# Will this change to a Trainium2 kernel pass its check?

The kernel runs 3 model parts in a row (opt350, modernb, gemma1b) on the 8 cores of one Trainium2 chip. It is written with Tile and Bass and kept as a source tree under src/, which a build step joins into one file. The check builds it, runs it in the instruction-level simulator with the race detector on, and compares the outputs with a reference. The source before the change passes.

## The change

~~~diff
--- a/src/common/arena.py
+++ b/src/common/arena.py
@@ -1,5 +1,5 @@
 import random
-from dataclasses import dataclass
+from dataclasses import dataclass, replace
 from concourse import bass
 from src.common.base import BF16, F32
 SBUF_BYTES = 196 * 1024
@@ -32,10 +32,18 @@
 def place(bufs, phase_of, limit=SBUF_BYTES, tries=800):
     every, bufs = bufs, [b for b in bufs if not b.over]
     life = {b.name: (phase_of[b.born], phase_of[b.dies]) for b in bufs}
+    assert len(life) == len(bufs), "two buffers have one name"
+    glued = {b.name: [q for q in bufs if q.name in b.over.split()] for b in every if b.over}
     for b in every:
-        if b.over:
-            life[b.over] = (life[b.over][0], phase_of[b.dies])
-    assert len(life) == len(bufs), "two buffers have one name"
+        if not b.over:
+            continue
+        below = glued[b.name]
+        assert len(below) == len(b.over.split()) and b.bytes <= sum(q.bytes for q in below), b.name
+        life[below[0].name] = (min(life[q.name][0] for q in below), phase_of[b.dies])
+        if len(below) > 1:
+            bufs = [q for q in bufs if q not in below]
+            bufs.append(replace(below[0], shape=(1, sum(q.bytes for q in below) // 2), dtype=BF16))
+            life |= {q.name: life[below[0].name] for q in below}
     assert all(lo <= hi for lo, hi in life.values()), [n for n, (lo, hi) in life.items() if lo > hi]
     order = sorted(bufs, key=lambda b: (-b.bytes, life[b.name]))
     best, top = pack(order, life)
@@ -52,7 +60,11 @@
             order, best, top = new, placed, height
     assert top <= limit, f"the plan needs {top} bytes of a partition, {limit} are there; live in each phase: {used}"
     offsets = {b.name: o for b, o in best}
-    return offsets | {b.name: offsets[b.over] for b in every if b.over}, top
+    for name, below in glued.items():
+        for q, next_one in zip(below, below[1:]):
+            offsets[next_one.name] = offsets[q.name] + q.bytes
+        offsets[name] = offsets[below[0].name]
+    return offsets, top
 class Arena:
     def __init__(self, tc, bufs, phase_of):
         self.tc = tc
--- a/src/gemma1b/load.py
+++ b/src/gemma1b/load.py
@@ -16,7 +16,7 @@
     whole = lambda name, source, rows=P: (name, lambda: matrix(ctx.arena(name)[:], ctx.ins[f"gemma1b_{source}"][:, :], rows))
     for name, make in [
         ("g_k", lambda: keys(ctx, "k")), whole("g_wq", "w_q"), ("g_wkv", lambda: kv(ctx)),
-        ("g_v", lambda: keys(ctx, "v")), whole("g_wo", "w_o"), whole("g_wgate", "w_gate"), whole("g_wup", "w_up"), whole("g_wdown", "w_down", FC),
+        ("g_v", lambda: keys(ctx, "v")), whole("g_wgate", "w_gate"), whole("g_wo", "w_o"), whole("g_wdown", "w_down", FC), whole("g_wup", "w_up"),
     ]:
         ctx.stream.later(name, make)
 def load_vectors(ctx):
--- a/src/gemma1b/plan.py
+++ b/src/gemma1b/plan.py
@@ -11,11 +11,11 @@
     Buf("g_v", (128, SEQ, CH, HD), BF16, "g_load_w", "g_mix"),
     Buf("g_wq", (128, KC, 4 * HD), BF16, "g_load_k", "g_qkv"),
     Buf("g_wkv", (128, KC, 2, HD), BF16, "g_load_w", "g_qkv"),
-    Buf("g_wo", (128, 8, D), BF16, "g_load_o", "g_proj"),
-    Buf("g_wgate", (128, KC, FH), BF16, "g_load_d", "g_up"),
-    Buf("g_wup", (128, KC, FH), BF16, "g_load_d", "g_up"),
-    Buf("g_wdown", (FC, 8, D), BF16, "g_load_d", "g_down"),
-    Buf("g_vectors", (128, 3 * HD), BF16, "o_load", "g_qkv"),
+    Buf("g_wgate", (128, KC, FH), BF16, "g_load_o", "g_up", over="g_k"),
+    Buf("g_wo", (128, 8, D), BF16, "g_load_o", "g_proj", over="g_wq"),
+    Buf("g_wdown", (FC, 8, D), BF16, "g_load_d", "g_down", over="m_wq m_wk"),
+    Buf("g_wup", (128, KC, FH), BF16, "g_load_d", "g_up", over="g_kT"),
+    Buf("g_vectors", (128, 3 * HD), BF16, "o_load", "g_rope"),
     Buf("g_gain_rows", (4, D), BF16, "o_load", "o_qkv1"),
     Buf("g_p", (128, 1152), BF16, "g_scores", "g_mix"),
     Buf("g_x", (128, WIDE), BF16, "g_in", "g_proj"),
@@ -23,13 +23,13 @@
     Buf("g_h", (128, WIDE), BF16, "g_in", "g_up"),
     Buf("g_hT", (128, KC, 32), BF16, "g_in", "g_up"),
     Buf("g_junk", (128, WIDE), BF16, "g_in", "g_out"),
-    Buf("g_hjunk", (128, HD), BF16, "g_in", "g_qkv"),
-    Buf("g_qn_out", (128, HD), F32, "g_in", "g_qkv"),
-    Buf("g_kn_out", (32, HD), F32, "g_in", "g_qkv"),
-    Buf("g_turn_a", (128, 2, 128), F32, "g_in", "g_qkv"),
-    Buf("g_turn_b", (128, 2, 128), F32, "g_in", "g_qkv"),
-    Buf("g_q", (128, HD), BF16, "g_in", "g_qkv"),
-    Buf("g_kv", (64, HD), BF16, "g_in", "g_qkv"),
+    Buf("g_hjunk", (128, HD), BF16, "g_in", "g_rope"),
+    Buf("g_qn_out", (128, HD), F32, "g_in", "g_rope"),
+    Buf("g_kn_out", (32, HD), F32, "g_in", "g_rope"),
+    Buf("g_turn_a", (128, 2, 128), F32, "g_in", "g_rope"),
+    Buf("g_turn_b", (128, 2, 128), F32, "g_in", "g_rope"),
+    Buf("g_q", (128, HD), BF16, "g_in", "g_rope"),
+    Buf("g_kv", (64, HD), BF16, "g_in", "g_rope"),
     Buf("g_vn", (1, SEQ, HD), BF16, "g_in", "g_mix"),
     Buf("g_pT", (128, 9, 128), BF16, "g_mix", "g_mix"),
     Buf("g_m", (64, HD), BF16, "g_mix", "g_mix"),
--- a/src/gemma1b/qkv.py
+++ b/src/gemma1b/qkv.py
@@ -54,7 +54,10 @@
             for j in range(n):
                 nc.tensor.matmul(out=ps[32 * j : 32 * j + 32], lhsT=hT[:, k], rhs=wq[:, k, HD * j : HD * j + HD] if n == 4 else wkv[:, k, j], start=k == 0, stop=k == KC - 1, tile_position=(0, 32 * j))
         yield FREE
+    ctx.g["qkv"] = psq, pskv
     yield
+def rope(ctx):
+    nc, A, (psq, pskv) = ctx.nc, ctx.arena, ctx.g["qkv"]
     qn = A("g_qn_out")
     kn = A("g_kn_out")
     head_norm(ctx, psq, slice(0, 128), ctx.g["g_qn"], qn)
--- a/src/schedule.py
+++ b/src/schedule.py
@@ -31,7 +31,7 @@
     ("m_load_a", "o_mix0 gains o_proj0 o_gather0 o_ffn0", "o_qkv1 tables o_attn1", ""),
     ("m_load_f g_load_k", "o_sum0 m_norm0 m_qkv0 m_keys0", "o_attn1b o_mix1 o_proj1 o_gather1", ""),
     ("g_load_w", "m_attnf m_projf m_ffnf m_sumf g_in", "o_ffn1", ""),
-    ("", "g_qkv", "room o_y00 switch", "g_keys"),
+    ("", "g_qkv g_rope", "room o_y00 switch", "g_keys"),
     ("g_load_o", "g_scores g_mix", "o_sum1 m_norm1 m_qkv1 room2", ""),
     ("g_load_d", "g_swap g_proj", "m_keys1 o_y01", ""),
     ("", "g_up g_down g_out", "m_attn1 m_proj1 m_share m_ffn m_sum", "m_proj0"),
@@ -72,6 +72,7 @@
         "g_in": lambda: [g_qkv.take_input(ctx)],
         "g_keys": lambda: [g_load.transpose_keys(ctx)],
         "g_qkv": lambda: [g_qkv.qkv(ctx)],
+        "g_rope": lambda: [g_qkv.rope(ctx)],
         "o_ffn1": lambda: [ffn.up(ctx, B1), ffn.down(ctx, B1), ffn.scatter_parts(ctx, B1)],
         "g_scores": lambda: [g_attention.scores(ctx), g_attention.softmax(ctx)],
         "g_mix": lambda: [g_attention.mix(ctx)],
~~~

## Review

The change lets one buffer lie over several others and moves gemma weights onto g_k, g_wq, m_wq, m_wk and g_kT. Which lines of src/common/arena.py place the buffers?

~~~text
$ cat -n src/common/arena.py | sed -n '1,80p'
1	import random
2	from dataclasses import dataclass
3	from concourse import bass
4	from src.common.base import BF16, F32
5	SBUF_BYTES = 196 * 1024
6	ALIGN = 64
7	@dataclass(frozen=True)
8	class Buf:
9	    name: str
10	    shape: tuple
11	    dtype: object
12	    born: str
13	    dies: str
14	    over: str = ""
15	    @property
16	    def bytes(self):
17	        size = {BF16: 2, F32: 4}[self.dtype]
18	        for n in self.shape[1:]:
19	            size *= n
20	        return -(-size // ALIGN) * ALIGN
21	def pack(order, life):
22	    placed = []
23	    for b in order:
24	        lo, hi = life[b.name]
25	        offset = 0
26	        for start, end in sorted((o, o + q.bytes) for q, o in placed if life[q.name][0] <= hi and lo <= life[q.name][1]):
27	            if offset + b.bytes <= start:
28	                break
29	            offset = max(offset, end)
30	        placed.append((b, offset))
31	    return placed, max(o + b.bytes for b, o in placed)
32	def place(bufs, phase_of, limit=SBUF_BYTES, tries=800):
33	    every, bufs = bufs, [b for b in bufs if not b.over]
34	    life = {b.name: (phase_of[b.born], phase_of[b.dies]) for b in bufs}
35	    for b in every:
36	        if b.over:
37	            life[b.over] = (life[b.over][0], phase_of[b.dies])
38	    assert len(life) == len(bufs), "two buffers have one name"
39	    assert all(lo <= hi for lo, hi in life.values()), [n for n, (lo, hi) in life.items() if lo > hi]
40	    order = sorted(bufs, key=lambda b: (-b.bytes, life[b.name]))
41	    best, top = pack(order, life)
42	    used = [sum(b.bytes for b in bufs if life[b.name][0] <= i <= life[b.name][1]) for i in range(max(phase_of.values()) + 1)]
43	    rng = random.Random(1)
44	    for _ in range(tries):
45	        if top == max(used):
46	            break
47	        new = list(order)
48	        for _ in range(rng.choice((1, 1, 2, 3))):
49	            new.insert(rng.randrange(len(new)), new.pop(rng.randrange(min(len(new), 40))))
50	        placed, height = pack(new, life)
51	        if height <= top:
52	            order, best, top = new, placed, height
53	    assert top <= limit, f"the plan needs {top} bytes of a partition, {limit} are there; live in each phase: {used}"
54	    offsets = {b.name: o for b, o in best}
55	    return offsets | {b.name: offsets[b.over] for b in every if b.over}, top
56	class Arena:
57	    def __init__(self, tc, bufs, phase_of):
58	        self.tc = tc
59	        self.bufs = {b.name: b for b in bufs}
60	        self.offsets, self.top = place(bufs, phase_of)
61	        self.phase_of, self.now, self.lane = phase_of, 0, "main"
62	        self.tiles, self.consts, self.turns, self.traced = {}, {}, {}, set()
63	        self.before = {b.name: [q.name for q in bufs if self.shares(b, q) and phase_of[q.dies] <= phase_of[b.born] and q.dies != b.born] for b in bufs}
64	    def shares(self, b, q):
65	        at, to = self.offsets[b.name], self.offsets[q.name]
66	        return b is not q and at < to + q.bytes and to < at + b.bytes
67	    def can_make(self, name):
68	        return all(self.bufs[q].dies in self.traced for q in self.before[name])
69	    def can_start(self, stage):
70	        return all(self.can_make(b.name) for b in self.bufs.values() if b.born == stage and b.name not in self.tiles)
71	    def blockers(self, stage):
72	        return {b.name: [q for q in self.before[b.name] if self.bufs[q].dies not in self.traced] for b in self.bufs.values() if b.born == stage and not self.can_make(b.name)}
73	    def open(self, stack):
74	        tc = self.tc
75	        self.pool = stack.enter_context(tc.tile_pool(name="plan", bufs=1))
76	        self.small = stack.enter_context(tc.tile_pool(name="work", bufs=2))
77	        self.banks = stack.enter_context(tc.tile_pool(name="banks", bufs=1, space=bass.MemoryType.PSUM))
78	    def __call__(self, name):
79	        b = self.bufs[name]
80	        lo, hi = self.phase_of[b.born], self.phase_of[b.dies]
~~~

Lines 32 to 55 place a covered buffer once and extend its life, and lines 63 to 72 hold a birth back until the stage in which each earlier sharer dies is traced. How does line 78 onward make a tile?

~~~text
$ cat -n src/common/arena.py | sed -n '78,150p'
78	    def __call__(self, name):
79	        b = self.bufs[name]
80	        lo, hi = self.phase_of[b.born], self.phase_of[b.dies]
81	        assert lo <= self.now <= hi, f"{name} lives in phases {lo}..{hi} ({b.born}..{b.dies}), used in {self.now}"
82	        if name not in self.tiles:
83	            busy = [q for q in self.before[name] if self.bufs[q].dies not in self.traced]
84	            assert not busy, f"{name} lies on bytes of {busy}, which are still in use"
85	            self.tiles[name] = self.pool.tile(list(b.shape), b.dtype, name=name, offset=self.offsets[name])
86	        return self.tiles[name]
87	    def slot(self, name):
88	        n = self.turns[name] = self.turns.get(name, -1) + 1
89	        t = self(name)
90	        return t[:, n % t.shape[1]]
91	    def work(self, name, shape, dtype, bufs=2):
92	        name = f"{name}_{self.lane}"
93	        return self.small.tile(list(shape), dtype, name=name, tag=name, bufs=bufs)
94	    def const(self, value):
95	        if value not in self.consts:
96	            t = self.consts[value] = self.small.tile([128, 1], F32, name=f"const{len(self.consts)}", bufs=1)
97	            self.tc.nc.gpsimd.memset(t[:], value)
98	        return self.consts[value]
99	    def bank(self, shape, dtype=F32, tag="any"):
100	        tag = {
101	            ("fast", "any"): "fast", ("fast", "mix"): "fast", ("fast", "x2"): "turn",
102	            ("main", "any"): "main", ("main", "x2"): "mix", ("side", "any"): "main", ("side", "x2"): "turn",
103	        }.get((self.lane, tag), tag)
104	        return self.banks.tile(list(shape), dtype, name=tag, tag=tag, bufs={"fast": 2, "main": 4}.get(tag, 1))
~~~

The placement code holds a birth back by phase and by traced stages. Which stages stand in which phase and lane in src/schedule.py?

~~~text
$ cat -n src/schedule.py | sed -n '1,80p'
1	from contextlib import ExitStack
2	from types import SimpleNamespace
3	from src.common.arena import Arena
4	from src.common.consts import Consts
5	from src.common.exchange import Exchange
6	from src.common.lanes import FREE, Lanes, Meter, ordered
7	from src.common.pipeline import Pipeline, Steps
8	from src.common.stream import Stream
9	from src.gemma1b import attention as g_attention
10	from src.gemma1b import ffn as g_ffn
11	from src.gemma1b import finish as g_finish
12	from src.gemma1b import load as g_load
13	from src.gemma1b import plan as g_plan
14	from src.gemma1b import qkv as g_qkv
15	from src.modernb import attention as m_attention
16	from src.modernb import ffn as m_ffn
17	from src.modernb import finish as m_finish
18	from src.modernb import keys as m_keys
19	from src.modernb import load as m_load
20	from src.modernb import plan as m_plan
21	from src.modernb import qkv as m_qkv
22	from src.modernb import tables as m_tables
23	from src.modernb.config import FAST, SET0, SET1
24	from src.opt350 import attention, ffn, finish, load, proj, qkv
25	from src.opt350 import plan as opt_plan
26	from src.opt350.config import BLOCKS
27	B0, B1 = BLOCKS
28	PHASES = [
29	    ("o_load", "", "", ""),
30	    ("", "", "o_qkv0 o_attn0", ""),
31	    ("m_load_a", "o_mix0 gains o_proj0 o_gather0 o_ffn0", "o_qkv1 tables o_attn1", ""),
32	    ("m_load_f g_load_k", "o_sum0 m_norm0 m_qkv0 m_keys0", "o_attn1b o_mix1 o_proj1 o_gather1", ""),
33	    ("g_load_w", "m_attnf m_projf m_ffnf m_sumf g_in", "o_ffn1", ""),
34	    ("", "g_qkv", "room o_y00 switch", "g_keys"),
35	    ("g_load_o", "g_scores g_mix", "o_sum1 m_norm1 m_qkv1 room2", ""),
36	    ("g_load_d", "g_swap g_proj", "m_keys1 o_y01", ""),
37	    ("", "g_up g_down g_out", "m_attn1 m_proj1 m_share m_ffn m_sum", "m_proj0"),
38	    ("", "", "m_out", ""),
39	]
40	PHASE_OF = {name: i for i, row in enumerate(PHASES) for names in row for name in names.split()}
41	NEEDS = {
42	    "o_mix0": "o_attn0", "m_norm0": "tables", "o_y00": "o_sum0", "g_scores": "g_keys", "switch": "m_ffnf o_ffn1",
43	    "m_keys1": "switch", "g_swap": "switch", "g_up": "m_qkv1", "m_attn1": "m_keys0", "m_proj0": "attended0",
44	    "m_share": "m_proj0",
45	}
46	FASTER = {"g_up": "m_attn1", "o_proj1": "o_sum0", "o_sum0": "o_attn1b", "m_ffn": "g_down", "m_sum": "g_out"}
47	REQUIRES = {name: f"{NEEDS.get(name, '')} {FASTER.get(name, '')}" for name in {**NEEDS, **FASTER}}
48	def stages(ctx):
49	    return {
50	        "o_qkv0": lambda: [ctx.consts.products(), qkv.transpose_x(ctx, B0), ctx.consts.more_products(), qkv.qkv(ctx, B0, ctx.columns.turn)],
51	        "o_attn0": lambda: [attention.attend(ctx, B0.tiles)],
52	        "o_mix0": lambda: [proj.exchange_mix(ctx, B0)],
53	        "gains": lambda: [load.early_gains(ctx)],
54	        "tables": lambda: [m_tables.tables(ctx), g_load.constants(ctx)],
55	        "o_qkv1": lambda: [qkv.transpose_x(ctx, B1), qkv.qkv(ctx, B1)],
56	        "o_proj0": lambda: [proj.project(ctx, B0)],
57	        "o_gather0": lambda: [proj.gather_x1(ctx, B0)],
58	        "o_ffn0": lambda: [ffn.up(ctx, B0), ffn.down(ctx, B0), ffn.scatter_parts(ctx, B0)],
59	        "o_attn1": lambda: [attention.attend(ctx, B1.tiles[:2])],
60	        "o_attn1b": lambda: [attention.attend(ctx, B1.tiles[2:])],
61	        "o_sum0": lambda: [finish.gains(ctx, B0), finish.finish(ctx, B0)],
62	        "o_mix1": lambda: [proj.exchange_mix(ctx, B1)],
63	        "m_norm0": lambda: [m_keys.send_fast_rows(ctx), m_qkv.norm(ctx, SET0)],
64	        "m_qkv0": lambda: [m_qkv.qkv(ctx, SET0)],
65	        "m_keys0": lambda: [m_keys.exchange(ctx, SET0)],
66	        "o_proj1": lambda: [proj.project(ctx, B1)],
67	        "o_gather1": lambda: [proj.gather_x1(ctx, B1)],
68	        "m_attnf": lambda: [m_attention.attend_fast(ctx)],
69	        "m_projf": lambda: [m_ffn.project(ctx, FAST)],
70	        "m_ffnf": lambda: [m_ffn.fast_ffn(ctx)],
71	        "m_sumf": lambda: [m_ffn.fast_sum(ctx)],
72	        "g_in": lambda: [g_qkv.take_input(ctx)],
73	        "g_keys": lambda: [g_load.transpose_keys(ctx)],
74	        "g_qkv": lambda: [g_qkv.qkv(ctx)],
75	        "o_ffn1": lambda: [ffn.up(ctx, B1), ffn.down(ctx, B1), ffn.scatter_parts(ctx, B1)],
76	        "g_scores": lambda: [g_attention.scores(ctx), g_attention.softmax(ctx)],
77	        "g_mix": lambda: [g_attention.mix(ctx)],
78	        "g_swap": lambda: [g_ffn.exchange_mix(ctx)],
79	        "o_sum1": lambda: [finish.gains(ctx, B1), finish.finish(ctx, B1)],
80	        "m_norm1": lambda: [m_qkv.norm(ctx, SET1)],
~~~

The change also alters the births and deaths of gemma buffers. Which buffers does src/gemma1b/plan.py list, with what sizes, births and deaths before the change?

~~~text
$ cat -n src/gemma1b/plan.py | sed -n '1,60p'
1	from src.common.arena import Buf
2	from src.common.base import BF16, EIGHT, F32
3	from src.gemma1b.config import CH, D, FC, FH, FT, HD, KC, S, SEQ, WIDE
4	SHARDS = {
5	    "gemma1b_k_past": (EIGHT, None, None, None), "gemma1b_v_past": (EIGHT, None, None, None),
6	    "gemma1b_w_gate": (None, EIGHT), "gemma1b_w_up": (None, EIGHT), "gemma1b_w_down": (EIGHT, None),
7	}
8	BUFS = [
9	    Buf("g_k", (128, SEQ, CH, HD), BF16, "g_load_k", "g_keys"),
10	    Buf("g_kT", (128, SEQ, 2, S), BF16, "g_keys", "g_scores"),
11	    Buf("g_v", (128, SEQ, CH, HD), BF16, "g_load_w", "g_mix"),
12	    Buf("g_wq", (128, KC, 4 * HD), BF16, "g_load_k", "g_qkv"),
13	    Buf("g_wkv", (128, KC, 2, HD), BF16, "g_load_w", "g_qkv"),
14	    Buf("g_wo", (128, 8, D), BF16, "g_load_o", "g_proj"),
15	    Buf("g_wgate", (128, KC, FH), BF16, "g_load_d", "g_up"),
16	    Buf("g_wup", (128, KC, FH), BF16, "g_load_d", "g_up"),
17	    Buf("g_wdown", (FC, 8, D), BF16, "g_load_d", "g_down"),
18	    Buf("g_vectors", (128, 3 * HD), BF16, "o_load", "g_qkv"),
19	    Buf("g_gain_rows", (4, D), BF16, "o_load", "o_qkv1"),
20	    Buf("g_p", (128, 1152), BF16, "g_scores", "g_mix"),
21	    Buf("g_x", (128, WIDE), BF16, "g_in", "g_proj"),
22	    Buf("g_x4", (128, WIDE), F32, "g_proj", "g_out"),
23	    Buf("g_h", (128, WIDE), BF16, "g_in", "g_up"),
24	    Buf("g_hT", (128, KC, 32), BF16, "g_in", "g_up"),
25	    Buf("g_junk", (128, WIDE), BF16, "g_in", "g_out"),
26	    Buf("g_hjunk", (128, HD), BF16, "g_in", "g_qkv"),
27	    Buf("g_qn_out", (128, HD), F32, "g_in", "g_qkv"),
28	    Buf("g_kn_out", (32, HD), F32, "g_in", "g_qkv"),
29	    Buf("g_turn_a", (128, 2, 128), F32, "g_in", "g_qkv"),
30	    Buf("g_turn_b", (128, 2, 128), F32, "g_in", "g_qkv"),
31	    Buf("g_q", (128, HD), BF16, "g_in", "g_qkv"),
32	    Buf("g_kv", (64, HD), BF16, "g_in", "g_qkv"),
33	    Buf("g_vn", (1, SEQ, HD), BF16, "g_in", "g_mix"),
34	    Buf("g_pT", (128, 9, 128), BF16, "g_mix", "g_mix"),
35	    Buf("g_m", (64, HD), BF16, "g_mix", "g_mix"),
36	    Buf("g_mixR", (128, 8, 8, 2), BF16, "switch", "g_proj"),
37	    Buf("g_mixS", (128, 8, 32), BF16, "g_swap", "g_proj"),
38	    Buf("g_gelu", (128, FT), F32, "g_up", "g_up"),
39	    Buf("g_hid", (128, FT), BF16, "g_up", "g_up"),
40	    Buf("g_hidT", (FC, 2, 128), BF16, "g_up", "g_down"),
41	    Buf("g_part", (128, WIDE), BF16, "g_down", "g_out"),
42	    Buf("g_y", (128, WIDE), BF16, "g_out", "g_out"),
43	    Buf("g_parts", (128, 8, WIDE), BF16, "switch", "g_out"),
44	]
~~~

In src/schedule.py line 29 to 38 g_k dies in phase 5, g_wq in phase 5 and g_kT in phase 6, all ahead of the births of the tiles over them. The bytes of m_wq and m_wk are to be reused by g_wdown from g_load_d in phase 7. In which stages are these two buffers born and dead in src/modernb/plan.py?

~~~text
$ cat -n src/modernb/plan.py | sed -n '1,80p'
1	from src.common.arena import Buf
2	from src.common.base import BF16, EIGHT, F32
3	from src.modernb.config import D, FAST_KEYS, FH, HC, HH, KC, SETS, T
4	SHARDS = {"modernb_w_gate": (None, EIGHT), "modernb_w_up": (None, EIGHT), "modernb_w_down": (EIGHT, None)}
5	BUFS = [
6	    *(Buf(f"m_w{n}", (128, KC, D), BF16, "m_load_a", "m_qkv1") for n in "qkv"),
7	    Buf("m_wo", (128, KC, D), BF16, "m_load_a", "m_proj1"),
8	    Buf("m_wgate", (128, KC, FH), BF16, "m_load_f", "m_ffn"),
9	    Buf("m_wup", (128, KC, FH), BF16, "m_load_f", "m_ffn"),
10	    Buf("m_wdown", (HC, 2, D), BF16, "m_load_f", "m_ffn"),
11	    Buf("m_partf", (96, 256), BF16, "m_ffnf", "m_ffnf"),
12	    Buf("m_partRf", (96, 8, 256), BF16, "o_qkv0", "m_sumf"),
13	    Buf("m_h2R0", (128, 8, KC, 16), BF16, "switch", "m_ffn"),
14	    Buf("m_h2R1", (128, 8, KC, 32), BF16, "switch", "m_ffn"),
15	    Buf("m_part", (128, 3, D), BF16, "m_ffn", "m_ffn"),
16	    Buf("m_partR", (128, 3, D), BF16, "switch", "m_sum"),
17	    Buf("m_send0", (64, 2, HH, 3, 16), BF16, "m_qkv0", "m_keys0"),
18	    Buf("m_send1", (64, 2, HH, 3, 32), BF16, "room", "m_keys1"),
19	    Buf("m_all0", (64, 8, 2 * HH * 3 * 16), BF16, "o_qkv0", "m_attn1"),
20	    Buf("m_all1", (64, 8, HH * 3 * 32), BF16, "switch", "m_attn1"),
21	    Buf("m_v0", (16, D), BF16, "m_qkv0", "m_keys0"),
22	    Buf("m_v1", (32, D), BF16, "room", "m_keys1"),
23	    Buf("m_vall0", (128, D), BF16, "o_qkv0", "m_attn1"),
24	    Buf("m_vall1", (128, 2, D), BF16, "switch", "m_attn1"),
25	    Buf("m_ysend", (8, D), BF16, "m_norm0", "m_keys0"),
26	    Buf("m_yall", (64, D), BF16, "o_qkv0", "m_projf"),
27	    Buf("m_p", (96, 3, T), BF16, "room2", "m_attn1"),
28	    Buf("m_pt", (128, 3, 3, 96), BF16, "room2", "m_attn1"),
29	    Buf("m_raw0", (32, 2, 32), BF16, "o_load", "o_qkv1"),
30	    Buf("m_raw1", (32, 2, 32), BF16, "o_load", "o_qkv1"),
31	    Buf("m_gap0", (32, T), F32, "o_load", "o_qkv1"),
32	    Buf("m_gap1", (32, T), F32, "o_load", "o_qkv1"),
33	    Buf("m_gapf", (32, 4, FAST_KEYS), F32, "o_load", "o_qkv1"),
34	    Buf("m_qf", (64, HH * 3, 32), BF16, "m_attnf", "m_attnf"),
35	    Buf("m_pf", (96, HH, FAST_KEYS), BF16, "m_attnf", "m_attnf"),
36	    Buf("m_ef", (96, HH, FAST_KEYS), BF16, "m_attnf", "m_attnf"),
37	    Buf("m_ptf", (FAST_KEYS, HH, 96), BF16, "m_attnf", "m_attnf"),
38	]
39	for s in SETS:
40	    n = s.name
41	    if s.block is not None:
42	        norm, qkv = ("room", "room") if n == "1" else ("m_norm0", "m_qkv0")
43	        BUFS += [
44	            Buf(f"m_hat{n}", (128, 512), BF16, norm, f"m_norm{n}"),
45	            Buf(f"m_hT{n}", (128, KC, 32), BF16, norm, f"m_qkv{n}"),
46	            Buf(f"m_turn{n}", (96, 2, HH, 2, 32), F32, qkv, f"m_qkv{n}"),
47	            Buf(f"m_cross{n}", (96, 2, HH, 2, 32), F32, qkv, f"m_qkv{n}"),
48	            Buf(f"m_qk{n}", (96, 2, 256), BF16, qkv, f"m_qkv{n}"),
49	            Buf(f"m_qT{n}", (64, HH, 96), BF16, qkv, "m_attn1"),
50	        ]
51	    fast, rows = n == "f", 32 if n == "f" else 8 * s.own
52	    ffn = "m_ffnf" if fast else "m_ffn"
53	    BUFS += [
54	        Buf(f"m_mixT{n}", (128, KC, 32), BF16, "m_attnf" if fast else "room2", f"m_proj{n}"),
55	        Buf(f"m_hat2{n}", (96, 256), BF16, f"m_proj{n}" if fast else "room2", f"m_proj{n}"),
56	        Buf(f"m_h2T{n}", (128, KC, 32 if fast else s.own), BF16, f"m_proj{n}" if fast else "room2", ffn if fast else "m_share"),
57	        Buf(f"m_gelu{n}", (HC, 2, rows), F32, ffn, ffn),
58	        Buf(f"m_hidT{n}", (HC, 2, rows), BF16, ffn, ffn),
59	        Buf(f"m_y{n}", (96, 256), BF16, "m_sumf" if fast else "m_sum", "g_in" if fast else "m_out"),
60	    ]
~~~

m_wq and m_wk die in m_qkv1 of phase 6, a phase ahead of g_load_d. The change reorders the weight names in src/gemma1b/load.py, and the queued weights pass through ctx.stream.later. In src/common/stream.py, what order is kept among the queued loads, and does a load that cannot start hold back those behind it?

~~~text
$ cat -n src/common/stream.py | sed -n '1,80p'
1	from concourse import mybir
2	from src.common.base import P
3	from src.common.lanes import At, columns
4	RUN = 512
5	RING = 12
6	RATE = 0.3e6
7	BACKLOG = 4
8	START = 2.0
9	def split(cols, most=RUN):
10	    return next(r for r in range(min(most, cols), 0, -1) if cols % r == 0)
11	def matrix(out, src, rows=P):
12	    cols = src.shape[1]
13	    r = split(cols)
14	    view = src.rearrange("(k p) c -> p k c", p=rows)
15	    return [(out[:, :, at : at + r], view[:, :, at : at + r]) for at in range(0, cols, r)]
16	class Stream:
17	    def __init__(self, ctx):
18	        self.ctx, self.n, self.done, self.arrival, self.queue = ctx, 0, START, {}, []
19	        self.ring = [ctx.tc.alloc_semaphore(f"stream{i}") for i in range(RING)]
20	    def load(self, name, transfers, engine=None, after=None):
21	        ctx, sem = self.ctx, self.ring[self.n % RING]
22	        self.n += 1
23	        engine = engine or ctx.nc.sync
24	        size = sum(columns(out) for out, _ in transfers) * transfers[0][0].shape[0] * 2
25	        self.done = self.arrival[name] = max(self.done, ctx.nc.busy["tensor"] + 2.0) + size / RATE
26	        with ctx.tc.tile_critical(name=f"load_{name}", done={(sem, 16 * len(transfers)): [ctx.arena(name)[:]]}):
27	            if after is not None:
28	                section = ctx.tc.active_crit_inst
29	                info = mybir.DependencyInfo(mybir.DependencyClass.Sync, mybir.DependencyReason.DATA)
30	                ctx.tc.add_manual_dep(section, after.ins.name, info, reason="pace of the weight stream")
31	            for out, in_ in transfers:
32	                engine.dma_start(out=out, in_=in_).then_inc(sem, 16)
33	    def later(self, name, make):
34	        self.queue.append((name, make))
35	    def emit(self):
36	        name, make = self.queue.pop(0)
37	        arena = self.ctx.arena
38	        here, arena.now = arena.now, arena.phase_of[arena.bufs[name].born]
39	        self.load(name, make(), after=self.ctx.nc.last_pe)
40	        arena.now = here
41	    def pump(self, now, quiet_until):
42	        arena = self.ctx.arena
43	        while self.queue and now >= quiet_until and self.done <= now + BACKLOG:
44	            if not arena.can_make(self.queue[0][0]):
45	                return
46	            self.emit()
47	    def need(self, *names):
48	        while any(name == queued for queued, _ in self.queue for name in names):
49	            self.emit()
50	        return At(max(self.arrival[name] for name in names))
~~~

The queue in src/common/stream.py keeps strict order. The change splits the qkv generator and keeps two PSUM tiles between its halves. Which tiles does src/gemma1b/qkv.py write and read on each side of the split?

~~~text
$ cat -n src/gemma1b/qkv.py | sed -n '1,80p'
1	from src.common.base import ACT, ALU, BF16, F32
2	from src.common.lanes import FREE
3	from src.common.norms import rsqrt
4	from src.gemma1b.config import EPS, HD, HEADS, KC, SEQ, SPLIT
5	from src.gemma1b.tiled import row_rstd, transposed, zero_bank
6	def take_input(ctx):
7	    nc, A, y, ident = ctx.nc, ctx.arena, ctx.arena("m_yf"), ctx.consts.ident
8	    ps = zero_bank(ctx)
9	    for j, (at, width) in enumerate(SPLIT):
10	        done = 0
11	        while done < width:
12	            src, col = divmod((at + done) % 768, 256)
13	            n = min(width - done, 256 - col)
14	            out = ps[32 * j : 32 * j + 32, done : done + n]
15	            nc.tensor.matmul(out=out, lhsT=ident[:96, 32 * src : 32 * src + 32], rhs=y[:, col : col + n], start=done == 0, stop=done + n == width, tile_position=(0, 32 * j))
16	            done += n
17	    yield
18	    nc.vector.tensor_copy(out=A("g_x")[:], in_=ps[:])
19	    yield
20	def head_norm(ctx, ps, rows, gain, out):
21	    nc, A = ctx.nc, ctx.arena
22	    junk = A("g_hjunk")
23	    ss = A.work("g_hss", [128, 1], F32)
24	    nc.scalar.activation(out=junk[rows], in_=ps[rows], func=ACT.Square, accum_out=ss[rows])
25	    rstd = rsqrt(nc, A, ss[rows], rows.stop, EPS, scale=1.0 / HD)
26	    nc.vector.scalar_tensor_tensor(out=out[rows], in0=ps[rows], scalar=rstd, in1=gain[rows], op0=ALU.mult, op1=ALU.mult)
27	def turn(ctx, v, rows, out, scale):
28	    nc, A = ctx.nc, ctx.arena
29	    cos, sin = ctx.g["cos"][rows], ctx.g["sin"][rows]
30	    lo, hi = v[rows, :128], v[rows, 128:]
31	    a = A("g_turn_a")
32	    b = A("g_turn_b")
33	    n = rows.stop
34	    nc.vector.tensor_tensor(out=a[rows], in0=v[rows].rearrange("p (two e) -> p two e", two=2), in1=cos.unsqueeze(1).to_broadcast([n, 2, 128]), op=ALU.mult)
35	    nc.gpsimd.tensor_tensor(out=b[rows, 0], in0=hi, in1=sin, op=ALU.mult)
36	    nc.gpsimd.tensor_tensor(out=b[rows, 1], in0=lo, in1=sin, op=ALU.mult)
37	    yield
38	    nc.vector.tensor_tensor(out=a[rows, 0], in0=a[rows, 0], in1=b[rows, 0], op=ALU.subtract)
39	    nc.vector.tensor_tensor(out=a[rows, 1], in0=a[rows, 1], in1=b[rows, 1], op=ALU.add)
40	    nc.vector.tensor_scalar(out=out[rows], in0=a[rows].rearrange("p two e -> p (two e)"), scalar1=scale, scalar2=None, op0=ALU.mult)
41	    yield
42	def qkv(ctx):
43	    yield ctx.stream.need("g_wq", "g_wkv")
44	    nc, A, wq, wkv, x = ctx.nc, ctx.arena, ctx.arena("g_wq"), ctx.arena("g_wkv"), ctx.arena("g_x")
45	    rstd = []
46	    yield from row_rstd(ctx, x[:], rstd)
47	    h, hT = A("g_h"), A("g_hT")
48	    nc.vector.scalar_tensor_tensor(out=h[:], in0=x[:], scalar=rstd[0], in1=ctx.g["g_a"][:], op0=ALU.mult, op1=ALU.mult)
49	    yield
50	    yield from transposed(ctx, h, "g_hT")
51	    psq, pskv = A.bank([128, HD]), A.bank([64, HD])
52	    for ps, n in ((psq, 4), (pskv, 2)):
53	        for k in range(KC):
54	            for j in range(n):
55	                nc.tensor.matmul(out=ps[32 * j : 32 * j + 32], lhsT=hT[:, k], rhs=wq[:, k, HD * j : HD * j + HD] if n == 4 else wkv[:, k, j], start=k == 0, stop=k == KC - 1, tile_position=(0, 32 * j))
56	        yield FREE
57	    yield
58	    qn = A("g_qn_out")
59	    kn = A("g_kn_out")
60	    head_norm(ctx, psq, slice(0, 128), ctx.g["g_qn"], qn)
61	    head_norm(ctx, pskv, slice(0, 32), ctx.g["g_kn"], kn)
62	    q = A("g_q")
63	    kv = A("g_kv")
64	    yield
65	    yield from turn(ctx, qn, slice(0, 128), q, 0.0625)
66	    yield from turn(ctx, kn, slice(0, 32), kv, 1.0)
67	    nc.scalar.activation(out=kv[32:64], in_=pskv[32:64], func=ACT.Copy)
68	    own = ctx.g["own"]
69	    qT = A.work("g_qT", [128, 2, SEQ, 32], BF16, bufs=1)
70	    nc.gpsimd.memset(qT[:], 0.0)
71	    kT = A.work("g_knT", [128, 2, SEQ], BF16, bufs=1)
72	    v = A("g_vn")
73	    ps = A.bank([128, 2, SEQ, HEADS])
74	    for c in range(2):
75	        nc.tensor.matmul(out=ps[:, c], lhsT=q[:, c * 128 : (c + 1) * 128], rhs=own[:], start=True, stop=True)
76	    nc.vector.tensor_copy(out=qT[:, :, :, :HEADS], in_=ps[:])
77	    ps = A.bank([128, 2, SEQ])
78	    for c in range(2):
79	        nc.tensor.matmul(out=ps[:, c], lhsT=kv[:32, c * 128 : (c + 1) * 128], rhs=own[:32, :, 0], start=True, stop=True)
80	    nc.vector.tensor_copy(out=kT[:], in_=ps[:])
~~~

The split holds psq and pskv across stages. The sizes of the covering and covered gemma tiles hang on constants of the model. What values do KC, D, FH, FC, SEQ, CH, HD and S have in src/gemma1b/config.py?

~~~text
$ grep -rnE = src/gemma1b/config.py
1:TOK, D, F = 16, 1152, 6912
2:HD, HEADS = 256, 4
3:S = 2176
4:CH = S // 128
5:EPS = 1e-6
6:KC = D // 128
7:SEQ = 2
8:SPLIT = [(0, 384), (384, 256), (640, 256), (896, 256)]
9:CHUNK0 = [0, 3, 5, 7]
10:WIDE = 384
11:FH = F // 8
12:FT = FH // 4
13:FC = FT // 2
~~~

KC is 9, D 1152, FH 864, CH 17, SEQ 2, HD 256, so g_k and g_kT hold 17408 bytes and g_wgate and g_wup need 15552; g_wq and g_wo each hold 18432. The printed lines show stream.need as the call that forces queued loads out without asking can_make. Which weights does src/gemma1b/ffn.py call it for, and which tiles does it read in each stage?

~~~text
$ cat -n src/gemma1b/ffn.py | sed -n '1,78p'
1	from src.common.base import ALU, BF16
2	from src.common.gelu import gelu_times, load_table
3	from src.common.lanes import SENT
4	from src.gemma1b.config import FC, FT, KC
5	from src.gemma1b.tiled import matmul_tiled, row_rstd, transposed, zero_bank
6	def exchange_mix(ctx):
7	    mixT, mixR = ctx.g["mixT"], ctx.arena("g_mixR")
8	    stat = ctx.arena("g_mixS")
9	    ctx.nc.real.gpsimd.memset(stat[:], 0.0)
10	    ctx.g["y"] = zero_bank(ctx)
11	    ctx.exchange.send("g_mix", mixR[:].rearrange("p r k b -> p r (k b)"), mixT[:].rearrange("p j c b -> p (j c b)"), gather="R p f -> S p R f")
12	    ctx.exchange.arrive("g_mix")
13	    yield SENT
14	def project(ctx):
15	    yield ctx.stream.need("g_wo")
16	    nc, A = ctx.nc, ctx.arena
17	    mixR = A("g_mixR")
18	    stat = A("g_mixS")
19	    nc.vector.tensor_copy(out=stat[:, :, :16].rearrange("p k (r b) -> p k r b", b=2), in_=mixR[:].rearrange("p r k b -> p k r b"))
20	    yield
21	    y, wo = ctx.g["y"], A("g_wo")
22	    matmul_tiled(ctx, y, lambda j, at, width: [(stat[:, k], wo[:, k, at : at + width]) for k in range(8)])
23	    yield
24	    rstd = []
25	    yield from row_rstd(ctx, y[:], rstd)
26	    x4 = A("g_x4")
27	    nc.vector.scalar_tensor_tensor(out=y[:], in0=y[:], scalar=rstd[0], in1=ctx.g["g_a2"][:], op0=ALU.mult, op1=ALU.mult)
28	    nc.vector.tensor_tensor(out=x4[:], in0=y[:], in1=A("g_x")[:], op=ALU.add)
29	    yield
30	def up(ctx):
31	    yield ctx.stream.need("g_wgate", "g_wup")
32	    nc, A, x4, w = ctx.nc, ctx.arena, ctx.arena("g_x4"), [ctx.arena("g_wgate"), ctx.arena("g_wup")]
33	    rstd = []
34	    yield from row_rstd(ctx, x4[:], rstd)
35	    h, hT = A("g_h"), A("g_hT")
36	    nc.vector.scalar_tensor_tensor(out=h[:], in0=x4[:], scalar=rstd[0], in1=ctx.g["g_m"][:], op0=ALU.mult, op1=ALU.mult)
37	    yield
38	    yield from transposed(ctx, h, "g_hT")
39	    load_table(ctx)
40	    ps = A.bank([128, 2, FT])
41	    for n in range(2):
42	        for k in range(KC):
43	            for j in range(4):
44	                nc.tensor.matmul(out=ps[32 * j : 32 * j + 32, n], lhsT=hT[:, k], rhs=w[n][:, k, j * FT : (j + 1) * FT], start=k == 0, stop=k == KC - 1, tile_position=(0, 32 * j))
45	    g = A("g_gelu")
46	    hid = A("g_hid")
47	    gelu_times(ctx, hid[:], ps[:, 0], ps[:, 1], g[:])
48	    yield
49	    ctx.g["z"] = zero_bank(ctx)
50	    hidT = A("g_hidT")
51	    pst = A.bank([FC, 2, 128], BF16)
52	    for c in range(2):
53	        nc.tensor.transpose(pst[:, c], hid[:, c * FC : (c + 1) * FC], ctx.consts.ident[:])
54	    yield
55	    nc.vector.tensor_copy(out=hidT[:], in_=pst[:])
56	    yield
57	def down(ctx):
58	    yield ctx.stream.need("g_wdown")
59	    nc, A, w, hidT = ctx.nc, ctx.arena, ctx.arena("g_wdown"), ctx.arena("g_hidT")
60	    ps = ctx.g["z"]
61	    matmul_tiled(ctx, ps, lambda j, at, width: [(hidT[:, i % 2, 32 * (i // 2) : 32 * (i // 2) + 32], w[:, i, at : at + width]) for i in range(8)])
62	    yield
63	    nc.vector.tensor_copy(out=A("g_part")[:], in_=ps[:])
64	    yield
~~~

The gemma ffn file calls stream.need for g_wo, for g_wgate with g_wup, and for g_wdown. src/common/stream.py line 26 gives tile_critical a done map of semaphore and count, with a ring of 12. What do docs say about done= on a reused semaphore?

~~~text
$ grep -rnE 'done=|done map|reus.*semaphore|semaphore.*(reus|clear|again)' docs
(library or docs, not printed)
~~~

Docs grep pointed to docs/trainium-docs/programming-models/02-tile.md lines 135 to 173: counts in a done map start at a section's entry and sections may share a semaphore. The overlap of a placed tile with several older ones is still open. What do the Tile docs say about tiles placed with offset=?

~~~text
$ grep -rnE 'offset=|manual_schedule' docs/trainium-docs/programming-models/02-tile.md
(library or docs, not printed)
~~~

Tile docs line 48 makes a first write on overlapped bytes wait for the last use of older tiles. Sizes of modernb buffers decide whether g_wdown's 18432 bytes fit over m_wq and m_wk, which the assert in place compares. What values do D and KC have in the modernb config?

~~~text
$ grep -rnE '^[A-Z0-9_, ]+ =' src/modernb/config.py
2:T, D, F = 384, 768, 1152
3:HD, HEADS = 64, 12
4:HH = 4
5:EPS = 1e-5
6:REACH = 64
7:KC = D // 128
8:ROWS = Rows(32, D, 3)
9:FH = F // 8
10:HC = FH // 2
11:FAST_KEYS = 96
15:SET0 = Set("0", 16, 0)
16:SET1 = Set("1", 32, 1)
17:FAST = Set("f", 16, None)
18:SETS = (SET0, SET1, FAST)
~~~

modernb D is 768 and KC 6, so two tiles of 9216 bytes give g_wdown its 18432. The packing search stays open. Every covering pair otherwise fits and is ordered by lines that were read. Does the check of the changed kernel agree?

## Verdict

1. The change lays g_wgate over g_k, g_wo over g_wq, g_wup over g_kT and g_wdown over m_wq with m_wk, reorders these loads and splits qkv.
2. Bytes: 15552 fit in 17408 (g_k, g_kT), 18432 equal g_wq, and 18432 equal two modernb weights of 9216. The merged block gives m_wk the next offset.
3. Overwrites: before is computed from offsets and includes the covered tiles. They die in phases 5, 5, 6 and 6, ahead of births in 6, 6, 7 and 7. pump asks can_make; Tile makes a first write on older bytes wait for their last use.
4. Forced loads: need in g_proj comes after g_keys and g_qkv. g_up requires m_qkv1, the last stage of m_wq and m_wk.
5. Split: g_rope follows g_qkv in the same lane; no bank request stands between them, and rope buffers live to g_rope in the same phase.
6. The risk that weighs most is room: phase 6 gains 17408 bytes, phases 7 and 8 gain 3712. The packing search was not run, so memory stays open; it likely holds.

Forecast: passes.

## The check

~~~text
tile_stack_opt350_modernb_gemma1b.py: 39 modules, 1970 lines
Relative error of output 0 in the simulator: 4.240e-03
Relative error of output 1 in the simulator: 6.572e-03
Relative error of output 2 in the simulator: 9.404e-03
1 passed
~~~

## What the pass rests on

The changed kernel passed with relative errors below one percent, so the check does agree. The new line of src/common/arena.py that sets m_wk behind m_wq is a candidate. What do Tile docs lines 46 to 66 say of two overlapping tiles whose uses alternate?

~~~text
$ cat -n docs/trainium-docs/programming-models/02-tile.md | sed -n '44,72p'
(library or docs, not printed)
~~~

How do the lines of src/common/arena.py read now where the life of a covered tile and the offset of the second covered tile are set?

~~~text
$ cat -n src/common/arena.py | sed -n '32,80p'
32	def place(bufs, phase_of, limit=SBUF_BYTES, tries=800):
33	    every, bufs = bufs, [b for b in bufs if not b.over]
34	    life = {b.name: (phase_of[b.born], phase_of[b.dies]) for b in bufs}
35	    assert len(life) == len(bufs), "two buffers have one name"
36	    glued = {b.name: [q for q in bufs if q.name in b.over.split()] for b in every if b.over}
37	    for b in every:
38	        if not b.over:
39	            continue
40	        below = glued[b.name]
41	        assert len(below) == len(b.over.split()) and b.bytes <= sum(q.bytes for q in below), b.name
42	        life[below[0].name] = (min(life[q.name][0] for q in below), phase_of[b.dies])
43	        if len(below) > 1:
44	            bufs = [q for q in bufs if q not in below]
45	            bufs.append(replace(below[0], shape=(1, sum(q.bytes for q in below) // 2), dtype=BF16))
46	            life |= {q.name: life[below[0].name] for q in below}
47	    assert all(lo <= hi for lo, hi in life.values()), [n for n, (lo, hi) in life.items() if lo > hi]
48	    order = sorted(bufs, key=lambda b: (-b.bytes, life[b.name]))
49	    best, top = pack(order, life)
50	    used = [sum(b.bytes for b in bufs if life[b.name][0] <= i <= life[b.name][1]) for i in range(max(phase_of.values()) + 1)]
51	    rng = random.Random(1)
52	    for _ in range(tries):
53	        if top == max(used):
54	            break
55	        new = list(order)
56	        for _ in range(rng.choice((1, 1, 2, 3))):
57	            new.insert(rng.randrange(len(new)), new.pop(rng.randrange(min(len(new), 40))))
58	        placed, height = pack(new, life)
59	        if height <= top:
60	            order, best, top = new, placed, height
61	    assert top <= limit, f"the plan needs {top} bytes of a partition, {limit} are there; live in each phase: {used}"
62	    offsets = {b.name: o for b, o in best}
63	    for name, below in glued.items():
64	        for q, next_one in zip(below, below[1:]):
65	            offsets[next_one.name] = offsets[q.name] + q.bytes
66	        offsets[name] = offsets[below[0].name]
67	    return offsets, top
68	class Arena:
69	    def __init__(self, tc, bufs, phase_of):
70	        self.tc = tc
71	        self.bufs = {b.name: b for b in bufs}
72	        self.offsets, self.top = place(bufs, phase_of)
73	        self.phase_of, self.now, self.lane = phase_of, 0, "main"
74	        self.tiles, self.consts, self.turns, self.traced = {}, {}, {}, set()
75	        self.before = {b.name: [q.name for q in bufs if self.shares(b, q) and phase_of[q.dies] <= phase_of[b.born] and q.dies != b.born] for b in bufs}
76	    def shares(self, b, q):
77	        at, to = self.offsets[b.name], self.offsets[q.name]
78	        return b is not q and at < to + q.bytes and to < at + b.bytes
79	    def can_make(self, name):
80	        return all(self.bufs[q].dies in self.traced for q in self.before[name])
~~~

Docs line 48 makes the first write of an overlapping tile wait for the last use of the older one, and lines 63 to 66 of src/common/arena.py set the second covered tile behind the first. If m_wk takes the offset of m_wq instead, does the build find a cycle?

Line 65 of src/common/arena.py places m_wk q.bytes behind m_wq inside the merged block, and g_wdown covers both. Without the addition m_wk starts on the bytes of m_wq. The m_wk load must then wait for the last read of m_wq, which stands in m_qkv1. PE keeps written order, and m_qkv0 reads m_wk before m_qkv1 is reached. The load waits for PE and PE waits for the load, a cycle that Tile's scheduler should report at the build.

~~~diff
--- a/src/common/arena.py
+++ b/src/common/arena.py
@@ -62,7 +62,7 @@
     offsets = {b.name: o for b, o in best}
     for name, below in glued.items():
         for q, next_one in zip(below, below[1:]):
-            offsets[next_one.name] = offsets[q.name] + q.bytes
+            offsets[next_one.name] = offsets[q.name]
         offsets[name] = offsets[below[0].name]
     return offsets, top
 class Arena:
~~~

Deadlock at the build is likely: Tile's scheduler should report the m_wk load waiting for the bytes of m_wq, whose last read in m_qkv1 stands behind the m_wk reads of m_qkv0 on PE.

~~~text
tile_stack_opt350_modernb_gemma1b.py: 39 modules, 1970 lines
E   concourse.bass_interp.DeadlockException: Deadlock detected!
E   Tile g_v_1345 (needed by I-4295, InstRemoteWaitInc from src/common/stream.py:26) is waiting for a slot of tag 'offset=54272 bytes=17408 bufs=1 align_bytes=32' of pool 'plan' (bufs=1); live tiles on the bytes of that tag's free slots: o_wo_197, o_xown1_218.
E   Tile m_wgate_780 (needed by I-4254, InstRemoteWaitInc from src/common/stream.py:26) is waiting for a slot of tag 'offset=163328 bytes=1728 bufs=1 align_bytes=32' of pool 'plan' (bufs=1); live tiles on the bytes of that tag's free slots: core_205, m_raw0_224, m_raw1_231.
E   Tile m_wdown_790 (needed by I-4264, InstRemoteWaitInc from src/common/stream.py:26) is waiting for a slot of tag 'offset=150016 bytes=3072 bufs=1 align_bytes=32' of pool 'plan' (bufs=1); live tiles on the bytes of that tag's free slots: m_gap0_282, m_gap1_286, m_gapf_290.
E   Tile m_hT0_1170 (needed by I-1227, InstMemset from src/common/lanes.py:41) is waiting for a slot of tag 'offset=116224 bytes=384 bufs=1 align_bytes=32' of pool 'plan' (bufs=1); live tiles on the bytes of that tag's free slots: o_mixR0_292.
E   Tile m_qf_1366 (needed by I-1367, InstMemset from src/common/lanes.py:41) is waiting for a slot of tag 'offset=88064 bytes=768 bufs=1 align_bytes=32' of pool 'plan' (bufs=1); live tiles on the bytes of that tag's free slots: o_mixR1_293.
E   Tile m_wk_543 (needed by I-4228, InstRemoteWaitInc from src/common/stream.py:26) is waiting for a slot of tag 'offset=0 bytes=9216 bufs=1 align_bytes=32' of pool 'plan' (bufs=1); all of that tag's slots are held by m_wq_475.
E   If the tiles on a line above must be live at the same time, raise bufs= for their tag or give some of them another tag.
E   If tiles on the same bytes must be live at the same time, give one of them other bytes, for example with offset= or a larger ring window.
Core 0 deadlocked waiting for tile slot g_v_1345 (space=SB, bytes=2228224, tag=Some("offset=54272 bytes=17408 bufs=1 align_bytes=32_plan_95")) in I-4295
Core 0 deadlocked waiting for tile slot m_wgate_780 (space=SB, bytes=221184, tag=Some("offset=163328 bytes=1728 bufs=1 align_bytes=32_plan_95")) in I-4254
Core 0 deadlocked waiting for tile slot m_wdown_790 (space=SB, bytes=393216, tag=Some("offset=150016 bytes=3072 bufs=1 align_bytes=32_plan_95")) in I-4264
Core 0 deadlocked waiting for tile slot m_hT0_1170 (space=SB, bytes=49152, tag=Some("offset=116224 bytes=384 bufs=1 align_bytes=32_plan_95")) in I-1227
Core 0 deadlocked waiting for tile slot m_qf_1366 (space=SB, bytes=98304, tag=Some("offset=88064 bytes=768 bufs=1 align_bytes=32_plan_95")) in I-1367
Core 0 deadlocked waiting for tile slot m_wk_543 (space=SB, bytes=1179648, tag=Some("offset=0 bytes=9216 bufs=1 align_bytes=32_plan_95")) in I-4228
(cores stuck: [0]; every core's waits and its program are in check.log)
1 failed
~~~

## Why

In src/common/arena.py, place packs m_wq and m_wk as one merged block, then sets m_wk at the offset of m_wq plus q.bytes; g_wdown takes the offset of m_wq and covers both. The plan has both weights live from m_load_a to m_qkv1, and inside the block they keep separate bytes. The changed kernel passed. With q.bytes taken away, the build ended in a deadlock: m_wk_543 waited for the slot at offset 0 that m_wq_475 held, and five other tiles waited too. That run bears out the separate bytes; no run isolates the order of the loads, the g_rope split, the can_make check or the other three coverings. In these runs, two weights live over the same stages held on separate bytes and failed at the build on shared ones.

Read before the verdict: src/common/arena.py:1-80, src/common/arena.py:78-150, src/schedule.py:1-80, src/gemma1b/plan.py:1-60, src/modernb/plan.py:1-80, src/common/stream.py:1-80, src/gemma1b/qkv.py:1-80, src/gemma1b/ffn.py:1-78.
